# Will this change to a Trainium2 kernel pass its check?

The kernel runs 3 model parts in a row (internvit, dcn, santa) on the 8 cores of one Trainium2 chip. It is written with Tile and Bass and kept as a source tree under src/, which a build step joins into one file. The check builds it, runs it in the instruction-level simulator with the race detector on, and compares the outputs with a reference. The source before the change passes.

## The change

~~~diff
--- a/src/dcn/flow.py
+++ b/src/dcn/flow.py
@@ -10,10 +10,10 @@
     env.exchange.scatter(sb["dcn_hid1r"][:], sb["dcn_hid1"][:])
 def branches(env):
     ring, norm = env.banks.ring("dcn"), Norm(env, env.banks.ring("dcn_small"))
-    env.stream.enter("dcn_cross1", depth=8, behind="third left", upto="sa_wdown_1")
+    env.stream.enter("dcn_cross1", depth=8, behind="third left")
     rest.cross1(env, ring, norm)
     rest.deep2(env, ring, norm)
-    env.stream.enter("dcn_deep2", depth=8, after=["dcn_hid2s"], upto="sa_wdown_3")
+    env.stream.enter("dcn_deep2", depth=8, after=["dcn_hid2s"], upto="sa_wdown_4")
     norm.inverse()
     return ring, norm
 def last(env, ring, norm):
@@ -21,5 +21,5 @@
     y0 = results.FirstHalfOfY0(env)
     y0.turn()
     y0.copy(0)
-    return y0, rest.deep3(env, ring, {3: [lambda: results.turn_second_half_of_y0(env)]})
+    return y0, rest.deep3(env, ring, {3: [lambda: results.rows_of_y0s_second_half(env)]})
 
--- a/src/internvit/back.py
+++ b/src/internvit/back.py
@@ -28,7 +28,6 @@
     finish.total(env, 0, env.banks.ring("iv_small"))
     env.exchange.gather(env.sb["dcn_xT"][:], env.sb["iv_yT0"][:], "R p c t -> S p R c t")
     mlp.down(env, 1, banks)
-    send_part(env, 1)
     warm.keep(env, banks[2], 2, env.sb["iv_hid1_0"][:])
 def finish_second(env):
     finish.total(env, 1, env.banks.ring("y0_1"))
--- a/src/internvit/plan.py
+++ b/src/internvit/plan.py
@@ -60,8 +60,8 @@
     out += halves("iv_h2all", [128, 8, 8, 64], BF16, ("iv_values", "iv_proj1"), up)
     for m in range(4):
         out += [Buf(f"iv_hid{b}_{m}", [128, 512], BF16, up[b], down[b]) for b in (0, 1)]
-    out += halves("iv_part", [128, 8, 8, 64], BF16, down, ("iv_up1", "dcn_cross1"))
-    out += halves("iv_recv", [128, 8, 512], BF16, ("iv_proj1", "iv_up1"), finish)
+    out += halves("iv_part", [128, 8, 8, 64], BF16, down, ("iv_up1", "dcn_deep2"))
+    out += halves("iv_recv", [128, 8, 512], BF16, ("iv_proj1", "dcn_cross1"), finish)
     out += [Buf("iv_yT0", [128, 8, 64], BF16, "iv_finish0", "dcn_cross1"), Buf("iv_yT1", [128, 8, 64], BF16, "iv_finish1", "dcn_deep3")]
     return out
 
--- a/src/results.py
+++ b/src/results.py
@@ -33,11 +33,12 @@
         env.nc.gpsimd.memset(env.sb[yT][:, :, PAIR:], 0.0)
 def turn_y1(env):
     copy_twice(env, Y1, Y1.turn(env, env.banks.ring("y1"), env.sb["dcn_y1"]), env.nc.scalar.copy)
-def turn_second_half_of_y0(env):
+def rows_of_y0s_second_half(env):
     copy_twice(env, Y0[1], Y0[1].turn(env, env.banks.ring("y0_1"), [env.sb["iv_yT1"]]), env.nc.scalar.copy)
-def send_second_half_of_y0(env):
+    send(env, Y0[1])
+def send_y1(env):
     env.nc.gpsimd.keepalive_nop([env.nc.gpsimd.lower_ap(env.sb["sa_hall"][:])])
-    send(env, Y0[1])
+    send(env, Y1)
 def send(env, rows):
     env.exchange.send_to_zero(rows.slots(env), rows.whole(env), rows.mine(env))
 def store_y1(env):
--- a/src/santa/flow.py
+++ b/src/santa/flow.py
@@ -25,12 +25,13 @@
     results.turn_y1(env)
     y0.turn()
     y0.copy(3)
-    results.send_second_half_of_y0(env)
     y0.store([(results.Y0[1], env.outs[0], CUTS[1])], ["sa_hall"])
     results.clear_y2(env)
-def perceptron(env):
+    return statistics
+def perceptron(env, statistics):
     sb, banks = env.sb, env.banks.ids("sa_up")
-    results.send(env, results.Y1)
+    statistics.send()
+    results.send_y1(env)
     warm.keep(env, env.banks.ids("sa_warm")[0], 2, sb["sa_wup_0"][:, 0, 0:512])
     spread = norm.Spread(env)
     spread.combine()
--- a/src/santa/norm.py
+++ b/src/santa/norm.py
@@ -29,7 +29,8 @@
             self.nc.tensor.matmul(out, self.weights, self.sb["sa_sq"][:, m, :], start=m == 0, stop=m == HALF - 1)
         for i, ps in enumerate((self.means, self.squares)):
             self.nc.scalar.copy(stats[:, i, :], ps[0:1].rearrange("p s t -> p (s t)"))
-        self.env.exchange.gather(self.sb["sa_statsr"][:], stats[:], "R p k t -> S p R k t")
+    def send(self):
+        self.env.exchange.gather(self.sb["sa_statsr"][:], self.sb["sa_stats"][:], "R p k t -> S p R k t")
 class Spread:
     def __init__(self, env):
         self.env, self.nc, self.sb = env, env.nc, env.sb
--- a/src/santa/plan.py
+++ b/src/santa/plan.py
@@ -16,7 +16,7 @@
         Buf("sa_c", [128, 8, 48], BF16, "sa_norm", "sa_norm"),
         Buf("sa_sq", [128, 8, 48], BF16, "sa_norm", "sa_norm"),
         Buf("sa_stats", [1, 2, 48], F32, "sa_norm", "sa_finish"),
-        Buf("sa_statsr", [1, 8, 2, 48], F32, "dcn_cross1", "sa_up"),
+        Buf("sa_statsr", [1, 8, 2, 48], F32, "sa_norm", "sa_up"),
         Buf("sa_scratch", [1, 2, 4, 48], F32, "sa_up", "sa_up"),
         Buf("sa_rows", [1, 2, 4, 48], F32, "sa_up", "sa_up"),
         Buf("sa_rows_parts", [1, 2, 2, 4, 48], BF16, "sa_up", "sa_up"),
--- a/src/schedule.py
+++ b/src/schedule.py
@@ -57,14 +57,15 @@
         front.attention(env, units, steps, folds)
     with meet([sb[n][:] for n in ("iv_h2all1", "iv_recv0")], 2, "second"):
         back.first_half(env)
-    with meet([sb[n][:] for n in ("dcn_xT", "iv_recv1", "dcn_hid1r", "dcn_x1r")], 4, "third"):
+    with meet([sb[n][:] for n in ("dcn_xT", "dcn_x1r", "dcn_hid1r")], 3, "third"):
         back.second_half(env)
         dcn_flow.columns(env)
     env.order.mark("third left", env.exchange.left)
-    with meet([sb[n][:] for n in ("dcn_statsr", "dcn_hid2s", "sa_hall", "sa_statsr", results.Y0[1].name)], 6, "fourth"):
+    with meet([sb[n][:] for n in ("iv_recv1", "dcn_statsr", "dcn_hid2s", results.Y0[1].name, "sa_hall")], 6, "fourth"):
+        back.send_part(env, 1)
         ring, norm = dcn_flow.branches(env)
         back.finish_second(env)
-        sa_flow.tokens(env, norm, *dcn_flow.last(env, ring, norm))
-    with meet([sb[n][:] for n in (results.Y1.name, "sa_recv0", "sa_recv1", results.Y2[0].name)], 5, "fifth"):
-        sa_flow.perceptron(env)
+        statistics = sa_flow.tokens(env, norm, *dcn_flow.last(env, ring, norm))
+    with meet([sb[n][:] for n in ("sa_statsr", results.Y1.name, "sa_recv0", "sa_recv1", results.Y2[0].name)], 6, "fifth"):
+        sa_flow.perceptron(env, statistics)
 
~~~

## Review

The change moves iv_part1's send into the fourth meeting, the sa_stats gather into the fifth, and the send of y0's second half earlier. It edits src/schedule.py around lines 57 to 70. How does that file define meet, the memory and the order of phases before the change?

~~~text
$ cat -n src/schedule.py | sed -n '1,75p'
1	from contextlib import ExitStack
2	from src import results
3	from src.common import consts, vectors
4	from src.common.arena import Arena
5	from src.common.banks import Banks
6	from src.common.env import Env
7	from src.common.kinds import ENG, PSUM
8	from src.common.tables import LN_EXP
9	from src.dcn import config as dcn_config
10	from src.dcn import first as dcn_first
11	from src.dcn import flow as dcn_flow
12	from src.dcn import plan as dcn_plan
13	from src.dcn import weights as dcn_weights
14	from src.internvit import back, front, qkv
15	from src.internvit import config as iv_config
16	from src.internvit import plan as iv_plan
17	from src.internvit import weights as iv_weights
18	from src.santa import config as sa_config
19	from src.santa import flow as sa_flow
20	from src.santa import plan as sa_plan
21	from src.santa import weights as sa_weights
22	STAGES = ["load", "iv_norm", "iv_values", "iv_attend0", "iv_proj0", "iv_proj1", "iv_up0", "iv_down0"]
23	STAGES += ["iv_up1", "iv_finish0", "iv_down1", "dcn_first", "dcn_cross1", "dcn_deep2", "iv_finish1", "dcn_deep3", "dcn_join"]
24	STAGES += ["sa_norm", "sa_up", "sa_down", "sa_finish"]
25	def run(tc, ins, outs):
26	    with ExitStack() as stack:
27	        pool = stack.enter_context(tc.tile_pool(name="arena", bufs=1))
28	        psum = stack.enter_context(tc.tile_pool(name="banks", bufs=1, space=PSUM))
29	        weights = iv_weights.weights(ins) + dcn_weights.weights(ins) + sa_weights.weights(ins)
30	        bufs = consts.buffers(STAGES[0], STAGES[-1]) + vectors.buffers(STAGES[0], STAGES[-1])
31	        bufs += iv_plan.buffers() + dcn_plan.buffers() + sa_plan.buffers() + results.buffers()
32	        bufs += [b for w in weights for b in w.buffers()]
33	        env = Env(tc, ins, outs, Arena(pool, STAGES, bufs), Banks(psum, iv_plan.BANKS, dcn_plan.BANKS, sa_plan.BANKS))
34	        env.stream.add(iv_weights.first_loads(ins), weights)
35	        stack.enter_context(tc.manual_schedule(engines={ENG.PE, ENG.Activation, ENG.DVE, ENG.Pool, ENG.SP}))
36	        setup(env)
37	        layers(env)
38	def setup(env):
39	    env.tables.use(LN_EXP)
40	    env.rank.on(env.nc.scalar)
41	    env.stream.enter("load", depth=8, upto="dcn_wd2_7")
42	    iv_weights.early_vectors(env)
43	    qkv.prepare(env)
44	    for page, prefix, names in (
45	        (0, "internvit", iv_config.VECTORS),
46	        (0, "dcn", dcn_config.VECTORS),
47	        (1, "dcn", dcn_config.MORE_VECTORS),
48	        (1, "santa", sa_config.VECTORS),
49	    ):
50	        for v in names:
51	            env.vectors.load(page, f"{prefix}_{v}", env.ins[f"{prefix}_{v}"][:], env.nc.gpsimd)
52	def layers(env):
53	    sb, meet = env.sb, env.exchange.open
54	    units, steps = front.keys_and_values(env)
55	    with meet([sb[n][:] for n in ("iv_mixr0", "iv_mixr1", "iv_h2all0")], 3, "first"):
56	        folds = [lambda: dcn_first.fold(env, "dcn_wd1"), lambda: dcn_first.fold(env, "dcn_wc0"), lambda: dcn_first.bias_plus_one(env)]
57	        front.attention(env, units, steps, folds)
58	    with meet([sb[n][:] for n in ("iv_h2all1", "iv_recv0")], 2, "second"):
59	        back.first_half(env)
60	    with meet([sb[n][:] for n in ("dcn_xT", "iv_recv1", "dcn_hid1r", "dcn_x1r")], 4, "third"):
61	        back.second_half(env)
62	        dcn_flow.columns(env)
63	    env.order.mark("third left", env.exchange.left)
64	    with meet([sb[n][:] for n in ("dcn_statsr", "dcn_hid2s", "sa_hall", "sa_statsr", results.Y0[1].name)], 6, "fourth"):
65	        ring, norm = dcn_flow.branches(env)
66	        back.finish_second(env)
67	        sa_flow.tokens(env, norm, *dcn_flow.last(env, ring, norm))
68	    with meet([sb[n][:] for n in (results.Y1.name, "sa_recv0", "sa_recv1", results.Y2[0].name)], 5, "fifth"):
69	        sa_flow.perceptron(env)
~~~

schedule.py lines 60 to 69 open each meeting with a list of receivers and a count: 4, 6 and 5 before the change. How does src/common/exchange.py use the count, the receivers and the order of sends and receives?

~~~text
$ cat -n src/common/exchange.py | sed -n '1,49p'
1	from contextlib import contextmanager
2	from src.common.rank import CORES, GROUP
3	from src.common.routes import Route, arms
4	class Exchange:
5	    def __init__(self, tc):
6	        self.tc, self.cc, self.left = tc, None, None
7	    @contextmanager
8	    def open(self, landing, transfers, stream):
9	        with self.tc.collective(replica_groups=GROUP, shared_outs=landing, sems=transfers + 1, stream=stream) as self.cc:
10	            self.used, self.sources, self.counted = 0, [], 0
11	            yield
12	            assert self.used == transfers, (self.used, transfers)
13	            if len(self.sources) > self.counted:
14	                self.leave()
15	    def leave(self):
16	        new, self.counted = self.sources[self.counted :], len(self.sources)
17	        inc = len(new) * self.tc.nc.gpsimd.remote_dma_broadcast_local_sem_inc
18	        self.left = self.cc.wait_inc(self.cc.sems[0], inc, acquire_for_writing=new, block_collective=True)
19	    def next_sem(self):
20	        self.used += 1
21	        return self.cc.sems[self.used]
22	    def _broadcast(self, out, mine, **form):
23	        sem = self.next_sem()
24	        inc = self.cc.remote_dma_broadcast_einops(out, mine, remote_sem=sem, local_sem=self.cc.sems[0], **form)
25	        self.sources.append(mine)
26	        self.cc.wait_inc(sem, inc, acquire=[out])
27	    def gather(self, out, mine, pattern="R p f -> S p R f"):
28	        self._broadcast(out, mine, repeat=pattern)
29	    def scatter(self, out, mine, pattern="R p S f -> S p R f"):
30	        self._broadcast(out, mine, rearrange=pattern)
31	    def swap(self, landing, mine, slots=False, ahead=None):
32	        sem, local = self.next_sem(), self.next_sem() if ahead is True else None
33	        for arm, rank in arms(self.tc):
34	            to, out = Route(arm, rank ^ 1), landing[:, rank % 2, :] if slots else landing
35	            self.cc.remote_dma(out, mine, remote_sem=sem, local_sem=local, pid=to.pid, routing_id=to.routing_id, dma_engine_mask=to.engines)
36	            self.cc.wait_inc(sem, Route(arm, rank, rank ^ 1).engines.bit_count(), acquire=[landing])
37	            if ahead not in (None, True):
38	                left, source = ahead
39	                self.cc.wait_inc(left, to.engines.bit_count(), acquire_for_writing=[source], block_collective=True)
40	        return local, mine
41	    def send_to_zero(self, slots, whole, mine):
42	        sem = self.next_sem()
43	        for arm, rank in arms(self.tc):
44	            to = Route(arm, 0)
45	            if rank:
46	                self.cc.remote_dma(slots[rank], mine, remote_sem=sem, pid=to.pid, routing_id=to.routing_id, dma_engine_mask=to.engines)
47	            else:
48	                arrivals = sum(Route(arm, 0, sender).engines.bit_count() for sender in range(1, CORES))
49	                self.cc.wait_inc(sem, arrivals, acquire=[whole])
~~~

exchange.py gives every transfer its own semaphore by index, declares a wait right after the send in _broadcast and swap, and in send_to_zero on rank 0 alone, which does not send; lines 13 to 18 wait for the broadcasts' sources on closing. What does src/internvit/back.py do around send_part, the lines before it and finish_second?

~~~text
$ cat -n src/internvit/back.py | sed -n '1,34p'
1	from src.common import warm
2	from src.common.tables import LN_EXP
3	from src.internvit import finish, mlp
4	from src.internvit.front import Project
5	def send_part(env, half):
6	    env.exchange.scatter(env.sb[f"iv_recv{half}"][:], env.sb[f"iv_part{half}"][:].rearrange("p s n t -> p s (n t)"))
7	def first_half(env):
8	    banks = env.banks.ids("iv_mlp")
9	    second, up = Project(env, 1, env.banks.ring("iv_second")), mlp.Up(env, 0, banks)
10	    up.multiply(0, range(0, 4))
11	    second.project(0)
12	    second.project(1)
13	    up.multiply(0, range(4, 8))
14	    second.center()
15	    up.multiply(1, range(0, 5))
16	    second.send()
17	    up.multiply(1, range(5, 8))
18	    for m in range(4):
19	        if m > 1:
20	            up.multiply(m)
21	        up.gelu(m)
22	    mlp.down(env, 0, banks[5:] + banks[:5])
23	    send_part(env, 0)
24	def second_half(env):
25	    banks = env.banks.ids("iv_mlp")
26	    mlp.up(env, 1, banks[1:])
27	    env.tables.use(LN_EXP)
28	    finish.total(env, 0, env.banks.ring("iv_small"))
29	    env.exchange.gather(env.sb["dcn_xT"][:], env.sb["iv_yT0"][:], "R p c t -> S p R c t")
30	    mlp.down(env, 1, banks)
31	    send_part(env, 1)
32	    warm.keep(env, banks[2], 2, env.sb["iv_hid1_0"][:])
33	def finish_second(env):
34	    finish.total(env, 1, env.banks.ring("y0_1"))
~~~

How do lines 1 to 24 of src/dcn/flow.py order columns, branches and last?

~~~text
$ cat -n src/dcn/flow.py | sed -n '1,24p'
1	from src import results
2	from src.dcn import first, rest
3	from src.dcn.norm import Norm
4	def columns(env):
5	    ring, sb = env.banks.ring("dcn"), env.sb
6	    first.own_columns(env)
7	    first.cross(env, ring)
8	    env.exchange.scatter(sb["dcn_x1r"][:], sb["dcn_x1"][:])
9	    first.deep(env, ring)
10	    env.exchange.scatter(sb["dcn_hid1r"][:], sb["dcn_hid1"][:])
11	def branches(env):
12	    ring, norm = env.banks.ring("dcn"), Norm(env, env.banks.ring("dcn_small"))
13	    env.stream.enter("dcn_cross1", depth=8, behind="third left", upto="sa_wdown_1")
14	    rest.cross1(env, ring, norm)
15	    rest.deep2(env, ring, norm)
16	    env.stream.enter("dcn_deep2", depth=8, after=["dcn_hid2s"], upto="sa_wdown_3")
17	    norm.inverse()
18	    return ring, norm
19	def last(env, ring, norm):
20	    norm.scale()
21	    y0 = results.FirstHalfOfY0(env)
22	    y0.turn()
23	    y0.copy(0)
24	    return y0, rest.deep3(env, ring, {3: [lambda: results.turn_second_half_of_y0(env)]})
~~~

How does src/common/arena.py fix buffer lifetimes and addresses?

~~~text
$ cat -n src/common/arena.py | sed -n '1,63p'
1	import random
2	from src.common.kinds import size_of
3	ALIGN = 64
4	SMALL = 2048
5	PROLOGUE = 3
6	LIMIT = 207 * 1024
7	class Buf:
8	    def __init__(self, name, shape, dtype, first, last, need=None, early=None):
9	        self.name, self.shape, self.dtype, self.first, self.last = name, list(shape), dtype, first, last
10	        self.need, self.early = need, early
11	    def bytes(self):
12	        n = size_of(self.dtype)
13	        for d in self.shape[1:]:
14	            n *= d
15	        return -(-n // ALIGN) * ALIGN
16	class Plan:
17	    def __init__(self, bufs, stages, seed):
18	        self.at = {s: i for i, s in enumerate(stages)}
19	        self.stages = stages
20	        self.placed, self.offset, self.born = [], {}, {}
21	        fixed, rng = [b for b in bufs if b.first is not None], random.Random(seed)
22	        rng.shuffle(fixed)
23	        weight = {b.name: b.bytes() * rng.uniform(1, 8) for b in fixed}
24	        fixed.sort(key=lambda b: (self.at[b.last] < PROLOGUE, -weight[b.name]))
25	        fits = all(self.put(b, self.at[b.first]) for b in fixed)
26	        born, self.lateness = 0, 0 if fits else float("inf")
27	        for b in bufs if fits else ():
28	            if b.first is None:
29	                tries = range(max(born, self.at[b.early]), self.at[b.need] + 1)
30	                born = next((s for s in tries if self.put(b, s)), len(stages))
31	                self.lateness += born * b.bytes() if born < len(stages) else float("inf")
32	    def put(self, b, born):
33	        last, n = self.at[b.last], b.bytes()
34	        assert born <= last, b.name
35	        busy = sorted((o, o + m) for o, m, lo, hi in self.placed if lo <= last and born <= hi)
36	        gaps, end = [], 0
37	        for o, e in busy + [(LIMIT, LIMIT)]:
38	            if o - end >= n:
39	                gaps.append((end, o))
40	            end = max(end, e)
41	        if not gaps:
42	            return False
43	        small = n < SMALL and b.first is not None
44	        spot = gaps[-1][1] - n if small else gaps[0][0] if b.first is None else min(gaps, key=lambda g: g[1] - g[0])[0]
45	        self.placed.append((spot, n, born, last))
46	        self.offset[b.name], self.born[b.name] = spot, self.stages[born]
47	        return True
48	def best_plan(bufs, stages, tries=200):
49	    plan = min((Plan(bufs, stages, seed) for seed in range(tries)), key=lambda p: p.lateness)
50	    assert plan.lateness < float("inf"), "arena: no plan fits"
51	    return plan
52	class Arena:
53	    def __init__(self, pool, stages, bufs):
54	        self.pool = pool
55	        self.bufs = {b.name: b for b in bufs}
56	        assert len(self.bufs) == len(bufs), "two buffers of one name"
57	        self.plan = best_plan(bufs, stages)
58	        self.tiles = {}
59	    def __getitem__(self, name):
60	        if name not in self.tiles:
61	            b = self.bufs[name]
62	            self.tiles[name] = self.pool.tile(b.shape, b.dtype, name=name, tag=name, offset=self.plan.offset[name])
63	        return self.tiles[name]
~~~

What lifetimes does src/internvit/plan.py set for iv_part, iv_recv, iv_hid and iv_yT, with the tuple ends in halves?

~~~text
$ cat -n src/internvit/plan.py | sed -n '1,66p'
1	from src.common.arena import Buf
2	from src.common.kinds import BF16, F32
3	BANKS = {
4	    "iv_warm": (0,),
5	    "iv_turned": (4, 5, 6, 7),
6	    "iv_qkv": (2, 3),
7	    "iv_early_scores": (0, 1),
8	    "iv_scores": (0, 1, 2, 3),
9	    "iv_shifted": (4, 5),
10	    "iv_mixed": (6, 7),
11	    "iv_mlp": (0, 1, 2, 3, 4, 5),
12	    "iv_small": (6, 7),
13	    "iv_second": (6, 7, 4),
14	    "y0_0": (0, 1, 2, 3),
15	    "y0_1": (7,),
16	}
17	def halves(name, shape, dtype, first, last):
18	    return [Buf(f"{name}{b}", shape, dtype, first[b], last[b]) for b in (0, 1)]
19	def buffers():
20	    out = [
21	        Buf("iv_h", [128, 4, 1024], BF16, "iv_norm", "iv_norm"),
22	        Buf("iv_stats", [128, 8, 2, 6], F32, "iv_norm", "iv_norm"),
23	        Buf("iv_mv", [128, 8, 2], F32, "iv_norm", "iv_norm"),
24	        Buf("iv_rstd", [128, 8, 2], F32, "iv_norm", "iv_norm"),
25	        Buf("iv_hT", [128, 8, 1024], BF16, "iv_norm", "iv_values"),
26	        Buf("iv_wq", [128, 8, 128], BF16, "load", "iv_norm"),
27	        Buf("iv_wk", [128, 8, 128], BF16, "load", "iv_norm"),
28	        Buf("iv_wv", [128, 8, 128], BF16, "load", "iv_values"),
29	        Buf("iv_rows", [128, 128], BF16, "load", "iv_values"),
30	        Buf("iv_early_raw", [128, 16], BF16, "load", "iv_norm"),
31	        Buf("iv_early", [128, 16], F32, "load", "iv_norm"),
32	        Buf("iv_v", [128, 8, 256], BF16, "load", "iv_proj0"),
33	        Buf("iv_mixT", [128, 2, 8, 64], BF16, "iv_attend0", "iv_down0"),
34	        Buf("iv_own", [64, 2, 1024], BF16, "load", "iv_proj0"),
35	        Buf("iv_lsb_a", [128, 8], F32, "load", "iv_proj1"),
36	        Buf("iv_lsb_m", [128, 8], F32, "load", "iv_proj1"),
37	        Buf("iv_bm", [128, 8], BF16, "iv_attend0", "iv_proj1"),
38	        Buf("iv_bup", [128, 4], F32, "iv_norm", "iv_up1"),
39	    ]
40	    out += [Buf("iv_inv", [128, 2, 512], F32, "iv_attend0", "iv_proj0")]
41	    out += [Buf(f"iv_pt{i}", [128, 512], BF16, "iv_values", "iv_proj0") for i in range(4)]
42	    out += [Buf(f"iv_tops{u}", [128, 4, 2], F32, "load", "iv_proj0") for u in range(4)]
43	    out += [Buf(f"iv_x{t}", [128, 1024], BF16, "load", "iv_norm") for t in range(8)]
44	    for h in (0, 1):
45	        out += [
46	            Buf(f"iv_q{h}", [128, 1024], BF16, "load", "iv_proj0"),
47	            Buf(f"iv_k{h}", [128, 1024], BF16, "load", "iv_proj0"),
48	            Buf(f"iv_max{h}", [128, 4, 65], BF16, "load", "iv_proj0"),
49	        ]
50	    proj, up, down, finish = (("iv_proj0", "iv_proj1"), ("iv_up0", "iv_up1"), ("iv_down0", "iv_down1"), ("iv_finish0", "iv_finish1"))
51	    normed = ("iv_proj0", "iv_down0")
52	    out += halves("iv_mixr", [128, 8, 64], BF16, ("iv_values", "iv_values"), ("iv_proj0", "iv_up0"))
53	    out += halves("iv_xb", [128, 8, 64], F32, ("iv_attend0", "iv_attend0"), normed)
54	    out += halves("iv_xbb", [128, 8, 64], F32, ("iv_attend0", "iv_attend0"), finish)
55	    out += halves("iv_x1", [128, 8, 64], BF16, proj, normed)
56	    out += halves("iv_c", [128, 8, 64], BF16, proj, normed)
57	    out += halves("iv_sq", [128, 8, 64], BF16, proj, normed)
58	    out += halves("iv_inv_m", [128, 2, 64], F32, proj, normed)
59	    out += halves("iv_h2", [128, 8, 64], BF16, proj, down)
60	    out += halves("iv_h2all", [128, 8, 8, 64], BF16, ("iv_values", "iv_proj1"), up)
61	    for m in range(4):
62	        out += [Buf(f"iv_hid{b}_{m}", [128, 512], BF16, up[b], down[b]) for b in (0, 1)]
63	    out += halves("iv_part", [128, 8, 8, 64], BF16, down, ("iv_up1", "dcn_cross1"))
64	    out += halves("iv_recv", [128, 8, 512], BF16, ("iv_proj1", "iv_up1"), finish)
65	    out += [Buf("iv_yT0", [128, 8, 64], BF16, "iv_finish0", "dcn_cross1"), Buf("iv_yT1", [128, 8, 64], BF16, "iv_finish1", "dcn_deep3")]
66	    return out
~~~

In which order does src/santa/flow.py issue the statistics, the turns, the sends and the stores in tokens and perceptron?

~~~text
$ cat -n src/santa/flow.py | sed -n '1,52p'
1	from src import results
2	from src.common import warm
3	from src.common.tables import GELU
4	from src.common.tokens import CUTS
5	from src.santa import finish, mlp, norm
6	from src.santa.config import MINE, OTHERS
7	def tokens(env, dcn, y0, deep):
8	    norm.prepare(env)
9	    halves = [(slice(4 * g, 4 * g + 4), ps) for g, ps in enumerate(deep)]
10	    for chunks, ps in halves:
11	        dcn.join(MINE, chunks, ps)
12	        norm.gain(env, chunks)
13	    env.exchange.gather(env.sb["sa_hall"][:], env.sb["sa_x"][:], "R p c t -> S p R c t")
14	    env.stream.enter("sa_norm", depth=8, after=["sa_hall"])
15	    statistics = norm.Statistics(env, env.banks.ring("sa_small"))
16	    statistics.mean()
17	    for chunks, ps in halves:
18	        for others in OTHERS:
19	            dcn.join(others, chunks, ps)
20	    y0.turn()
21	    statistics.variance()
22	    y0.copy(1)
23	    y0.turn()
24	    y0.copy(2)
25	    results.turn_y1(env)
26	    y0.turn()
27	    y0.copy(3)
28	    results.send_second_half_of_y0(env)
29	    y0.store([(results.Y0[1], env.outs[0], CUTS[1])], ["sa_hall"])
30	    results.clear_y2(env)
31	def perceptron(env):
32	    sb, banks = env.sb, env.banks.ids("sa_up")
33	    results.send(env, results.Y1)
34	    warm.keep(env, env.banks.ids("sa_warm")[0], 2, sb["sa_wup_0"][:, 0, 0:512])
35	    spread = norm.Spread(env)
36	    spread.combine()
37	    env.tables.use(GELU)
38	    first = mlp.FirstUnits(env, banks[:3])
39	    spread.spread(env.banks.ring("sa_spread"))
40	    first.finish()
41	    mlp.up(env, banks[3:] + banks[:3], range(3, 8))
42	    results.store_y1(env)
43	    for half in (0, 1):
44	        mlp.down(env, half, env.banks.ids("sa_down"))
45	        env.exchange.scatter(sb[f"sa_recv{half}"][:], sb[f"sa_part{half}"][:].rearrange("p s n t -> p s (n t)"))
46	    warm.keep(env, env.banks.ids("sa_warm")[0], 8, sb["sa_wdown_0"][:, 0, 0:512])
47	    ring = env.banks.ring("sa_total")
48	    for half in (0, 1):
49	        finish.total(env, half, ring)
50	        results.send_y2(env, half)
51	        warm.keep(env, env.banks.ids("sa_warm")[0], 5 * (1 - half), sb["sa_wdown_0"][:, 0, 0:512])
52	    results.store_y2(env)
~~~

plan.py line 63 of internvit would let iv_part1 die at dcn_deep2, while exchange.py line 18 frees sent sources in leave; hazards: source reuse, landing reuse. Where in src/ do leave, left, mark, hold and swap occur?

~~~text
$ grep -rnE 'leave\(|\.left|\.mark\(|\.hold\(|swap\(|keepalive_nop|tile_critical|wait_inc' src
src/schedule.py:63:    env.order.mark("third left", env.exchange.left)
src/dcn/first.py:25:        env.order.mark(weight, first)
src/dcn/norm.py:48:        return self.env.exchange.swap(sb["dcn_statsr"][:], stats[:], ahead=True)
src/dcn/rest.py:37:    env.exchange.swap(env.sb["dcn_hid2s"][:], hid2, slots=True, ahead=ahead)
src/common/stream.py:38:        with self.env.tc.tile_critical(name=name, done=done) as section:
src/common/stream.py:40:                self.env.order.hold(section, behind)
src/common/stream.py:42:                nc.sync.keepalive_nop([nc.sync.lower_ap(ap) for ap in after])
src/common/exchange.py:6:        self.tc, self.cc, self.left = tc, None, None
src/common/exchange.py:14:                self.leave()
src/common/exchange.py:15:    def leave(self):
src/common/exchange.py:18:        self.left = self.cc.wait_inc(self.cc.sems[0], inc, acquire_for_writing=new, block_collective=True)
src/common/exchange.py:26:        self.cc.wait_inc(sem, inc, acquire=[out])
src/common/exchange.py:31:    def swap(self, landing, mine, slots=False, ahead=None):
src/common/exchange.py:36:            self.cc.wait_inc(sem, Route(arm, rank, rank ^ 1).engines.bit_count(), acquire=[landing])
src/common/exchange.py:39:                self.cc.wait_inc(left, to.engines.bit_count(), acquire_for_writing=[source], block_collective=True)
src/common/exchange.py:49:                self.cc.wait_inc(sem, arrivals, acquire=[whole])
src/common/pipeline.py:16:        with self.env.tc.tile_critical(name=name, done=done):
src/results.py:27:                self.env.nc.sync.keepalive_nop([self.env.nc.sync.lower_ap(self.env.sb[n][:]) for n in after])
src/results.py:39:    env.nc.gpsimd.keepalive_nop([env.nc.gpsimd.lower_ap(env.sb["sa_hall"][:])])
~~~

Exchange.leave is called in src/ only at exchange.py line 14, on closing a meeting, so iv_part1 would be released at the fourth meeting's end. How do cross1, deep2 and deep3 in src/dcn/rest.py run, and what do their swap lines wait for?

~~~text
$ cat -n src/dcn/rest.py | sed -n '1,47p'
1	from src.common.kinds import ACT, ds
2	from src.common.matmul import accumulate
3	from src.common.tokens import OWN
4	PAIR = 2 * OWN
5	def chunk(env, out, weight, x, biases, m):
6	    cols = slice(m * 128, (m + 1) * 128)
7	    pairs = [(env.stream.chunk(weight, c)[:, cols], part) for c, part in enumerate(x)]
8	    accumulate(env.nc, out, pairs + [env.vectors.bias_pair(b, m, PAIR) for b in biases])
9	def arrived(env, name):
10	    return [env.sb[name][:, r, 128 * j : 128 * j + 128] for r in range(8) for j in (0, 1)]
11	def cross1(env, ring, norm):
12	    nc, sb = env.nc, env.sb
13	    at = (env.rank.on(nc.vector) % 2) * 4
14	    nc.vector.tensor_copy(sb["dcn_x1own"][:].rearrange("p (r j) t -> p r (j t)", j=2), sb["dcn_x1r"][:, ds(at, 4), :])
15	    for chunks in (slice(0, 4), slice(4, 6), slice(6, 8)):
16	        ps = ring.next([128, chunks.stop - chunks.start, PAIR])
17	        for m in range(chunks.start, chunks.stop):
18	            chunk(env, ps[:, m - chunks.start, :], "dcn_wc1", arrived(env, "dcn_x1r"), ["dcn_b_c1"], m)
19	        if chunks.start == 0:
20	            norm.first(ps)
21	            continue
22	        if chunks.start == 4:
23	            norm.pivot()
24	        norm.rest(ps, chunks)
25	        if chunks.start == 4:
26	            norm.center_first()
27	def deep2(env, ring, norm):
28	    ps, hid2 = ring.next([128, 4, PAIR]), env.sb["dcn_hid2"][:]
29	    for m in range(4):
30	        chunk(env, ps[:, m, :], "dcn_wd2", arrived(env, "dcn_hid1r"), ["dcn_b_d2"], m)
31	        if m == 0:
32	            ahead = norm.statistics()
33	            norm.gain()
34	    env.nc.scalar.activation(hid2, ps[:].rearrange("p m t -> p (m t)"), ACT.Relu)
35	    own = ds(env.rank.on(env.nc.vector) % 2, 1)
36	    env.nc.vector.tensor_copy(env.sb["dcn_hid2s"][:, own, :].rearrange("p o n -> p (o n)"), hid2)
37	    env.exchange.swap(env.sb["dcn_hid2s"][:], hid2, slots=True, ahead=ahead)
38	def deep3(env, ring, between):
39	    x = [env.sb["dcn_hid2s"][:, c // 4, c % 4 * PAIR : (c % 4 + 1) * PAIR] for c in range(8)]
40	    deep = []
41	    for m in range(8):
42	        if m % 4 == 0:
43	            deep.append(ring.next([128, 4, PAIR]))
44	        chunk(env, deep[-1][:, m % 4, :], "dcn_wd3", x, ["dcn_b_d3", "dcn_b_n"], m)
45	        for work in between.get(m, []):
46	            work()
47	    return deep
~~~

rest.py line 37 swaps dcn_hid2s with waits for the arrivals in dcn_hid2s and for the statistics source, neither of which names iv_part1, so it does not release iv_part1 before the close. Which buffers of src/dcn/plan.py are born between iv_finish1 and sa_norm, where iv_part1's bytes are free again?

~~~text
$ cat -n src/dcn/plan.py | sed -n '1,32p'
1	from src.common.arena import Buf
2	from src.common.kinds import BF16, F32
3	BANKS = {"dcn": (0, 1, 2, 3, 4, 5), "dcn_small": (6, 7), "y1": (7,)}
4	def buffers():
5	    return [
6	        Buf("dcn_bc0p1", [128, 2], F32, "load", "dcn_first"),
7	        Buf("dcn_xT", [128, 8, 8, 64], BF16, "iv_up1", "sa_norm"),
8	        Buf("dcn_own", [128, 2, 8, 64], BF16, "dcn_first", "dcn_first"),
9	        Buf("dcn_hid1", [128, 8, 256], BF16, "dcn_first", "dcn_cross1"),
10	        Buf("dcn_hid1r", [128, 8, 256], BF16, "iv_up1", "dcn_deep2"),
11	        Buf("dcn_x1", [128, 8, 256], BF16, "dcn_first", "dcn_cross1"),
12	        Buf("dcn_x1r", [128, 8, 256], BF16, "iv_up1", "dcn_cross1"),
13	        Buf("dcn_pair", [128, 8, 2, 64], BF16, "dcn_first", "dcn_cross1"),
14	        Buf("dcn_x1own", [128, 8, 128], BF16, "dcn_cross1", "dcn_cross1"),
15	        Buf("dcn_z", [128, 4, 128], F32, "dcn_cross1", "dcn_cross1"),
16	        Buf("dcn_x2", [128, 4, 128], BF16, "dcn_cross1", "dcn_cross1"),
17	        Buf("dcn_pivot", [128, 128], F32, "dcn_cross1", "sa_norm"),
18	        Buf("dcn_x1p", [128, 4, 128], F32, "dcn_cross1", "dcn_cross1"),
19	        Buf("dcn_c", [128, 8, 128], BF16, "dcn_cross1", "sa_norm"),
20	        Buf("dcn_sq", [128, 8, 128], BF16, "dcn_cross1", "dcn_deep2"),
21	        Buf("dcn_ss", [128, 128], F32, "dcn_deep2", "dcn_deep2"),
22	        Buf("dcn_stats", [128, 2, 128], F32, "dcn_deep2", "sa_norm"),
23	        Buf("dcn_statsr", [128, 2, 128], F32, "dcn_cross1", "sa_norm"),
24	        Buf("dcn_hid2", [128, 512], BF16, "dcn_deep2", "sa_norm"),
25	        Buf("dcn_hid2s", [128, 2, 512], BF16, "dcn_cross1", "dcn_deep3"),
26	        Buf("dcn_scratch", [128, 2, 128], F32, "iv_finish1", "sa_norm"),
27	        Buf("dcn_total", [128, 128], F32, "iv_finish1", "sa_norm"),
28	        Buf("dcn_inv", [128, 128], F32, "iv_finish1", "sa_norm"),
29	        Buf("dcn_t", [128, 8, 128], F32, "iv_finish1", "sa_norm"),
30	        Buf("dcn_u", [128, 8, 128], F32, "iv_finish1", "sa_norm"),
31	        Buf("dcn_y1", [128, 8, 128], BF16, "dcn_join", "sa_finish"),
32	    ]
~~~

dcn/plan.py lines 29 and 30 show dcn_t and dcn_u born at iv_finish1, able to take the bytes of iv_part1 while its send is unacknowledged. In src/dcn/norm.py, which engine writes dcn_t and dcn_u, and does that come before the sa_hall gather?

~~~text
$ cat -n src/dcn/norm.py | sed -n '1,67p'
1	from src.common import halves
2	from src.common.kinds import ACT, ALU, repeat
3	from src.common.tokens import OWN
4	from src.dcn.config import CHUNKS, EPS
5	MINE = CHUNKS // 2
6	FIRST = MINE // 2
7	def sides(ap):
8	    dims = " ".join("abc"[: len(ap.shape) - 2])
9	    return ap.rearrange(f"p {dims} (s t) -> p {dims} s t", t=OWN)
10	class Norm:
11	    def __init__(self, env, ring):
12	        self.env, self.nc, self.sb = env, env.nc, env.sb
13	        self.means, self.squares = ring.next([128, 2, 2 * OWN]), ring.next([128, 2 * OWN])
14	        self.c, self.sq = self.sb["dcn_c"], self.sb["dcn_sq"]
15	    def product(self, ps, chunks):
16	        z = self.sb["dcn_z"][:, : chunks.stop - chunks.start]
17	        self.nc.vector.tensor_mul(z, ps[:], self.sb["dcn_pair"][:, chunks].rearrange("p m s t -> p m (s t)"))
18	        return z
19	    def first(self, ps):
20	        z = self.product(ps, slice(0, FIRST))
21	        self.nc.vector.tensor_add(self.sb["dcn_x2"][:], z, self.sb["dcn_x1own"][:, :FIRST])
22	    def pivot(self):
23	        nc, sb, pivot, out = self.nc, self.sb, self.sb["dcn_pivot"], self.means[:, 0, :]
24	        for m in range(FIRST):
25	            nc.tensor.matmul(out, self.env.consts.mean[FIRST * 128][:], sb["dcn_x2"][:, m, :], start=m == 0, stop=m == FIRST - 1)
26	        nc.scalar.copy(pivot[:], out)
27	        nc.vector.tensor_sub(sb["dcn_x1p"][:], sb["dcn_x1own"][:, FIRST:], repeat(pivot[:], 1, MINE - FIRST))
28	    def rest(self, ps, chunks):
29	        z = self.product(ps, chunks)
30	        self.nc.vector.tensor_add(self.c[:, chunks], z, self.sb["dcn_x1p"][:, chunks.start - FIRST : chunks.stop - FIRST])
31	        self.square(chunks)
32	    def center_first(self):
33	        self.nc.vector.tensor_sub(self.c[:, :FIRST], self.sb["dcn_x2"][:], repeat(self.sb["dcn_pivot"][:], 1, FIRST))
34	        self.square(slice(0, FIRST))
35	    def square(self, chunks):
36	        self.nc.scalar.activation(self.sq[:, chunks], self.c[:, chunks], ACT.Square)
37	    def statistics(self):
38	        nc, sb, weights = self.nc, self.sb, self.env.consts.mean[MINE * 128][:]
39	        mean, stats, ss = self.means[:, 1, :], sb["dcn_stats"], sb["dcn_ss"]
40	        for m in range(FIRST, MINE):
41	            if m == FIRST + 2:
42	                self._squares(range(0, m), weights)
43	            nc.tensor.matmul(mean, weights, self.c[:, m, :], start=m == FIRST, stop=m == MINE - 1)
44	        self._squares(range(FIRST + 2, MINE), weights)
45	        nc.vector.tensor_add(stats[:, 0, :], mean, sb["dcn_pivot"][:])
46	        nc.scalar.activation(ss[:], mean, ACT.Square)
47	        nc.vector.tensor_sub(stats[:, 1, :], self.squares[:], ss[:])
48	        return self.env.exchange.swap(sb["dcn_statsr"][:], stats[:], ahead=True)
49	    def _squares(self, chunks, weights):
50	        for m in chunks:
51	            self.nc.tensor.matmul(self.squares[:], weights, self.sq[:, m, :], start=m == 0, stop=m == MINE - 1)
52	    def gain(self):
53	        g = self.env.vectors.spread("dcn_g_n", 2 * OWN)
54	        self.nc.vector.tensor_mul(self.c[:], self.c[:], g)
55	    def inverse(self):
56	        sb, total = self.sb, self.sb["dcn_total"][:]
57	        mine, other, scratch = (sb[f"dcn_{n}"][:] for n in ("stats", "statsr", "scratch"))
58	        halves.combine(self.env, sb["dcn_inv"][:], total, scratch, mine, other, EPS)
59	        self.nc.vector.scalar_tensor_tensor(total, total, 0.5, sb["dcn_pivot"][:], ALU.mult, ALU.subtract)
60	    def scale(self):
61	        sb, t, u = self.sb, self.sb["dcn_t"][:], self.sb["dcn_u"][:]
62	        self.nc.vector.tensor_mul(u, repeat(sb["dcn_total"][:], 1, MINE), self.env.vectors.spread("dcn_g_n", 2 * OWN))
63	        self.nc.vector.tensor_sub(t, self.c[:], u)
64	        self.nc.vector.tensor_mul(u, t, repeat(sb["dcn_inv"][:], 1, MINE))
65	    def join(self, tokens, chunks, deep):
66	        u, y1 = (sides(self.sb[name][:])[:, chunks, :, tokens] for name in ("dcn_u", "dcn_y1"))
67	        self.nc.vector.tensor_add(y1, u, sides(deep[:])[:, :, :, tokens])
~~~

dcn/norm.py lines 62 to 67 put dcn_u, dcn_t and dcn_y1 on nc.vector; dcn_u, dcn_t and the MINE tokens of dcn_y1 come ahead of the sa_hall gather. Which lines of src/santa/norm.py write sa_x before the sa_hall gather, and from which tile?

~~~text
$ cat -n src/santa/norm.py | sed -n '1,49p'
1	from src.common import halves
2	from src.common.kinds import repeat
3	from src.dcn.norm import sides
4	from src.santa.config import EPS, HALF, MINE, OWN, PAIR
5	def tokens(env, chunks=slice(None)):
6	    return sides(env.sb["dcn_y1"][:])[:, chunks, :, MINE]
7	def prepare(env):
8	    for i, name in enumerate(("g_m", "b_m")):
9	        env.nc.vector.tensor_copy(env.sb["sa_x"][:, :, PAIR + i], env.vectors.cols(f"santa_{name}"))
10	def gain(env, chunks):
11	    g = repeat(repeat(env.vectors.cols("santa_g_m")[:, chunks], 2, 2), 3, OWN)
12	    out = env.sb["sa_x"][:, chunks, 0:PAIR].rearrange("p m (s t) -> p m s t", s=2)
13	    env.nc.vector.tensor_mul(out, tokens(env, chunks), g)
14	class Statistics:
15	    def __init__(self, env, ring):
16	        self.env, self.nc, self.sb = env, env.nc, env.sb
17	        self.means, self.squares = (ring.next([128, 2, OWN]) for _ in range(2))
18	        self.weights = env.consts.mean[HALF * 128][:]
19	    def mean(self):
20	        x, c, sq = tokens(self.env), self.sb["sa_c"][:], self.sb["sa_sq"][:]
21	        for m in range(HALF):
22	            self.nc.tensor.matmul(self.means[:], self.weights, x[:, m], start=m == 0, stop=m == HALF - 1)
23	        self.nc.vector.tensor_sub(c.rearrange("p m (s t) -> p m s t", s=2), x, repeat(self.means[:], 1, HALF))
24	        self.nc.vector.tensor_mul(sq, c, c)
25	    def variance(self):
26	        stats = self.sb["sa_stats"]
27	        for m in range(HALF):
28	            out = self.squares[:].rearrange("p s t -> p (s t)")
29	            self.nc.tensor.matmul(out, self.weights, self.sb["sa_sq"][:, m, :], start=m == 0, stop=m == HALF - 1)
30	        for i, ps in enumerate((self.means, self.squares)):
31	            self.nc.scalar.copy(stats[:, i, :], ps[0:1].rearrange("p s t -> p (s t)"))
32	        self.env.exchange.gather(self.sb["sa_statsr"][:], stats[:], "R p k t -> S p R k t")
33	class Spread:
34	    def __init__(self, env):
35	        self.env, self.nc, self.sb = env, env.nc, env.sb
36	        self.rows, self.parts = self.sb["sa_rows"], self.sb["sa_rows_parts"]
37	    def combine(self):
38	        mine, other = (self.sb["sa_statsr"][:, h::2].rearrange("p q k t -> p k q t") for h in (0, 1))
39	        halves.combine(self.env, self.rows[:, 0], self.rows[:, 1], self.sb["sa_scratch"][:], mine, other, EPS)
40	        high, low = self.parts[:, 0], self.parts[:, 1]
41	        self.nc.vector.tensor_copy(high, self.rows[:])
42	        self.nc.vector.tensor_sub(low, self.rows[:], high)
43	    def spread(self, ring):
44	        ps = ring.next([128, 2, 4, PAIR])
45	        for i in (0, 1):
46	            rhs = self.parts[:, i].rearrange("p k q t -> p (k q t)")
47	            self.nc.tensor.matmul(ps[:].rearrange("p k q t -> p (k q t)"), self.env.consts.ones[:], rhs, start=i == 0, stop=i == 1)
48	        self.nc.vector.tensor_copy(self.sb["sa_inv"][:], ps[:, 0])
49	        self.nc.vector.tensor_copy(self.sb["sa_total"][:], ps[:, 1])
~~~

santa/norm.py line 13 writes sa_x on nc.vector from dcn_y1. Open: the computed offsets, and whether the marker counts as a use.

## Verdict

1. The scatter of iv_part1 moves to the fourth meeting; the stats gather moves to the fifth. Lists and counts agree: xT, x1r, hid1r give 3; recv1, statsr with two semaphores, hid2s, sa_hall, y0_1 give 6; statsr, y1, recv0, recv1, y2 twice give 6 (exchange.py 19 to 42).
2. Landings: iv_recv1 is born at dcn_cross1 and sa_statsr at sa_norm, where their meetings open. Sending y0_1 earlier follows its own copies. These look closed.
3. Sources: leave, called at exchange.py 14 alone, names iv_part1 at the meeting's close. Before, that close was the third's, ahead of dcn_deep2. Now it is the fourth's, after tokens, yet iv_part1's bytes are free from iv_finish1 on.
4. dcn_t and dcn_u are born at iv_finish1. A first write over iv_part1 likely waits for the leave marker. That marker stands behind the sa_hall gather, which needs sa_x, from dcn_y1, from dcn_u: a cycle.
5. Open: the offsets were not computed. An 8192-byte hole with best fit likely takes one of these tiles. If the marker is not a use, a data race is the alternative; with no overlap it passes. Deadlock weighs most.

Forecast: deadlock.

## The check

~~~text
tile_stack_internvit_dcn_santa.py: 51 modules, 1696 lines
E   concourse.bass_interp.DeadlockException: Deadlock detected!
E   Tile y0_0_4605 (needed by I-4606, InstTensorCopy from src/results.py:23) is waiting for a slot of tag 'y0_0' (without tag= or offset=, a tile's tag is its name) of pool 'arena' (bufs=1); live tiles on the bytes of that tag's free slots: iv_part1_1552.
E   Tile dcn_u_4584 (needed by I-4585, InstTensorTensor from src/dcn/norm.py:62) is waiting for a slot of tag 'dcn_u' (without tag= or offset=, a tile's tag is its name) of pool 'arena' (bufs=1); live tiles on the bytes of that tag's free slots: iv_part1_1552.
E   If tiles on the same bytes must be live at the same time, give one of them other bytes, for example with offset= or a larger ring window.
Core 0 deadlocked waiting for tile slot y0_0_4605 (space=SB, bytes=1048576, tag=Some("y0_0_arena_95")) in I-4606
Core 0 deadlocked waiting for tile slot dcn_u_4584 (space=SB, bytes=524288, tag=Some("dcn_u_arena_95")) in I-4585
(cores stuck: [0]; every core's waits and its program are in check.log)
1 failed
~~~

## Finding the cause

The check names y0_0 and dcn_u both waiting on iv_part1's bytes, which confirms the overlap and fits a marker that counts as a use, though the message does not name what keeps iv_part1 live. Which instructions does check.log list as waiting, and does iv_part1's last user appear there?

~~~text
$ grep -rnE 'iv_part1|waiting for|RemoteWaitInc' check.log
2:Core 0, ins I-4586, InstTensorTensor from src/dcn/norm.py:63 deadlocked waiting for instruction I-4585, InstTensorTensor from src/dcn/norm.py:62 to complete in instruction I-4586
3:Core 0, ins I-4587, InstTensorTensor from src/dcn/norm.py:64 deadlocked waiting for instruction I-4585, InstTensorTensor from src/dcn/norm.py:62 to complete in instruction I-4587
4:Core 0, ins I-4587, InstTensorTensor from src/dcn/norm.py:64 deadlocked waiting for instruction I-4586, InstTensorTensor from src/dcn/norm.py:63 to complete in instruction I-4587
5:Core 0, ins I-4658, InstTensorCopy from src/results.py:14 deadlocked waiting for instruction I-4606, InstTensorCopy from src/results.py:23 to start in instruction I-4658
6:Core 0, ins I-4659, InstTensorCopy from src/results.py:15 deadlocked waiting for instruction I-4658, InstTensorCopy from src/results.py:14 to complete in instruction I-4659
7:Core 0, ins I-4659, InstTensorCopy from src/results.py:15 deadlocked waiting for instruction I-4587, InstTensorTensor from src/dcn/norm.py:64 to start in instruction I-4659
8:Core 0, ins I-4660, BassTileSwitchBlock from src/common/routes.py:12 deadlocked waiting for instruction I-4659, InstTensorCopy from src/results.py:15 to complete in instruction I-4660
9:Core 0, ins I-4660, BassTileSwitchBlock from src/common/routes.py:12 deadlocked waiting for instruction I-4658, InstTensorCopy from src/results.py:14 to complete in instruction I-4660
10:Core 0, ins I-5215, InstTensorCopy from src/santa/norm.py:9 deadlocked waiting for instruction I-4659, InstTensorCopy from src/results.py:15 to start in instruction I-5215
11:Core 0, ins I-5216, InstTensorCopy from src/santa/norm.py:9 deadlocked waiting for instruction I-5215, InstTensorCopy from src/santa/norm.py:9 to start in instruction I-5216
12:Core 0, ins I-5218, InstTensorTensor from src/dcn/norm.py:67 deadlocked waiting for instruction I-4587, InstTensorTensor from src/dcn/norm.py:64 to complete in instruction I-5218
13:Core 0, ins I-5218, InstTensorTensor from src/dcn/norm.py:67 deadlocked waiting for instruction I-5216, InstTensorCopy from src/santa/norm.py:9 to start in instruction I-5218
14:Core 0, ins I-5219, InstTensorTensor from src/santa/norm.py:13 deadlocked waiting for instruction I-5218, InstTensorTensor from src/dcn/norm.py:67 to complete in instruction I-5219
15:Core 0, ins I-5220, InstTensorTensor from src/dcn/norm.py:67 deadlocked waiting for instruction I-4587, InstTensorTensor from src/dcn/norm.py:64 to complete in instruction I-5220
16:Core 0, ins I-5220, InstTensorTensor from src/dcn/norm.py:67 deadlocked waiting for instruction I-5219, InstTensorTensor from src/santa/norm.py:13 to start in instruction I-5220
17:Core 0, ins I-5221, InstTensorTensor from src/santa/norm.py:13 deadlocked waiting for instruction I-5220, InstTensorTensor from src/dcn/norm.py:67 to complete in instruction I-5221
[cut]
~~~

Which need and last stages do the weights in src/santa/weights.py have?

~~~text
$ cat -n src/santa/weights.py | sed -n '1,6p'
1	from src.common.stream import Weight
2	def weights(ins):
3	    return [
4	        Weight("sa_wup", ins["santa_w_up"], "sa_up", "sa_up", early="iv_attend0"),
5	        Weight("sa_wdown", ins["santa_w_down"], "sa_down", "sa_finish", early="iv_down0"),
6	    ]
~~~

How do mark and hold in src/common/order.py use the wait that leave stores in left, and could a second leave in the fourth meeting disturb that?

~~~text
$ cat -n src/common/order.py | sed -n '1,9p'
1	from concourse import mybir
2	SYNC = mybir.DependencyInfo(mybir.DependencyClass.Sync, mybir.DependencyReason.DATA)
3	class Order:
4	    def __init__(self, tc):
5	        self.tc, self.marks = tc, {}
6	    def mark(self, name, inst):
7	        self.marks[name] = inst.ins
8	    def hold(self, inst, name):
9	        self.tc.add_manual_dep(inst, self.marks[name].name, SYNC, reason=f"held behind {name}")
~~~

Does src/dcn/flow.py, now changed, keep a place between deep2 and inverse where iv_part1's send could be waited out before any tile born at iv_finish1 is written?

~~~text
$ cat -n src/dcn/flow.py | sed -n '9,25p'
9	    first.deep(env, ring)
10	    env.exchange.scatter(sb["dcn_hid1r"][:], sb["dcn_hid1"][:])
11	def branches(env):
12	    ring, norm = env.banks.ring("dcn"), Norm(env, env.banks.ring("dcn_small"))
13	    env.stream.enter("dcn_cross1", depth=8, behind="third left")
14	    rest.cross1(env, ring, norm)
15	    rest.deep2(env, ring, norm)
16	    env.stream.enter("dcn_deep2", depth=8, after=["dcn_hid2s"], upto="sa_wdown_4")
17	    norm.inverse()
18	    return ring, norm
19	def last(env, ring, norm):
20	    norm.scale()
21	    y0 = results.FirstHalfOfY0(env)
22	    y0.turn()
23	    y0.copy(0)
24	    return y0, rest.deep3(env, ring, {3: [lambda: results.rows_of_y0s_second_half(env)]})
~~~

The printed check.log lines show the sa_x write I-5219 waiting for I-5218 (dcn/norm.py 67), that for I-4587, and that for the dcn_u write I-4585; the copy I-4658 (results.py 14) waits for the y0_0 copy I-4606; order.py stores the marker itself, so a second leave does not alter third left. Does waiting out iv_part1 right after deep2 clear the cycle?

The message names y0_0 (results.py 23) and dcn_u (dcn/norm.py 62) waiting for bytes still held by iv_part1. The change moved send_part(env, 1) into the fourth meeting and ended iv_part1 at dcn_deep2 in internvit/plan.py, so the arena gave its bytes to tiles born at iv_finish1. Its last use, however, is the wait in Exchange.leave (exchange.py 18), traced only when the fourth meeting closes. On Pool that wait stands behind the sa_hall gather. The gather needs sa_x from santa/norm.py 13, which needs dcn_y1 from dcn/norm.py 67 and therefore dcn_u; the y0_1 send ahead of it needs copies behind y0_0 as well. The tiles wait for leave, and leave waits for the tiles. Leaving after deep2 makes the planned lifetime true.

~~~diff
--- a/src/dcn/flow.py
+++ b/src/dcn/flow.py
@@ -13,6 +13,7 @@
     env.stream.enter("dcn_cross1", depth=8, behind="third left")
     rest.cross1(env, ring, norm)
     rest.deep2(env, ring, norm)
+    env.exchange.leave()
     env.stream.enter("dcn_deep2", depth=8, after=["dcn_hid2s"], upto="sa_wdown_4")
     norm.inverse()
     return ring, norm
~~~

The build likely gets past the tile slots, since iv_part1's last use now precedes scale and copy in program order. The closing leave then counts sa_x alone, as counted is advanced. The arena plan stays unchanged, and the check likely passes on all 8 cores.

~~~text
tile_stack_internvit_dcn_santa.py: 51 modules, 1697 lines
Relative error of output 0 in the simulator: 3.244e-03
Relative error of output 1 in the simulator: 5.148e-03
Relative error of output 2 in the simulator: 5.715e-03
1 passed
~~~

## Why

The change sends iv_part1 in the fourth meeting and lets its planned lifetime in src/internvit/plan.py end at dcn_deep2. Exchange.leave, which names iv_part1 as a sent source, was then traced at that meeting's close, after the sa_hall gather of sa_x. The build stopped with y0_0 and dcn_u waiting for bytes that live iv_part1 held; check.log shows the sa_x write I-5219 waiting for I-5218, that for I-4587, and that for I-4585, the write of dcn_u. This fits a cycle through leave, whose own wait the printed lines do not show; adding env.exchange.leave() after rest.deep2, and nothing else, made the check pass.

In these runs the build failed where leave for iv_part1 was traced after the writes of dcn_u and y0_0, and the check passed where it was traced before them.

Read before the verdict: src/schedule.py:1-75, src/common/exchange.py:1-49, src/internvit/back.py:1-34, src/dcn/flow.py:1-24, src/common/arena.py:1-63, src/internvit/plan.py:1-66, src/santa/flow.py:1-52, src/dcn/rest.py:1-47, src/dcn/plan.py:1-32, src/dcn/norm.py:1-67, src/santa/norm.py:1-49.
